# Will this change to a Trainium2 kernel pass its check?

The kernel runs 3 model parts in a row (starcoder3, gmlpb, pe) on the 8 cores of one Trainium2 chip. It is written with Tile and Bass and kept as a source tree under src/, which a build step joins into one file. The check builds it, runs it in the instruction-level simulator with the race detector on, and compares the outputs with a reference. The source before the change passes.

## The change

~~~diff
--- a/src/gmlp/order.py
+++ b/src/gmlp/order.py
@@ -4,10 +4,10 @@
 from src.star.order import fill
 def run(s):
     ring, big = s.banks.ring(1, 2), s.banks.ring(3, 4)
-    x, ready = s.y0[:64, :512], s.m["y0", 0]
+    x, ready = s.y0[:64, :512], list(s.m["y0", 0])
     for b in (0, 1):
         enter.norm_in(s, b, x, ready)
-        fill(s, 2 if b else 5)
+        fill(s, 2 if b else 3)
         enter.turn(s, b, ring)
         enter.project(s, b, big)
         if b == 0:
@@ -23,12 +23,11 @@
         if b == 0:
             plan.load_win1(s, (3,), s.m["gate"])
             plan.load_rest1(s)
-            down.pull(s, 0, 4, 1)
         fill(s, 2)
         out = (s.gX, s.y1)[b]
         ready = [gate.leave(s, b, ring, x, out)]
         if b == 0:
-            down.own(s, 0, 4, 1)
+            down.own(s, 0, 64, 80, s.down_ring, s.act)
             down.send_rows(s, 0)
             s.sp.wait(win0_over, (s.pe, s.pe.n))
             eplan.load(s, ("w_k",), None)
--- a/src/gmlp/pos.py
+++ b/src/gmlp/pos.py
@@ -9,7 +9,7 @@
             last = pe.e.transpose(half(ps)[:, r * 128 : (r + 1) * 128], s.wpos_raw[:, p, r * 128 : (r + 1) * 128], s.c["ident"])
         done = pe.mark(last)
         reads.append(done)
-        clock.wait(done, s.m["residual_sent"], s.m["h_read"])
+        clock.wait(done, s.m["residual_sent"], s.m["h_read"], s.m["folded", 0])
         out, src = s.posT[b][:, :, p * 128 : (p + 1) * 128], half(ps)[:, :512].rearrange("p (r q) -> p r q", r=4)
         mark = clock.mark(clock.e.copy(out, src) if clock is s.act else clock.e.tensor_copy(out, src))
         ring.give(i, mark)
--- a/src/pe/order.py
+++ b/src/pe/order.py
@@ -10,11 +10,12 @@
     enter.own_columns(s, s.pid["pool"])
     plan.store_y1(s)
     enter.normalise(s, [B(i) for i in (1, 2, 3, 4)])
-    down.pull(s, 1, 0, 5)
+    down.pull(s)
     big, small = B(1, 2), B(3, 4)
     for n in ("w_k", "w_q", "w_v"):
         qkv.evacuate(s, n, qkv.block(s, n, big), big, small)
     qkv.turn_v(s, small)
+    down.send(s, 3)
     sr, tr, mr = B(1, 2), B(3, 4), B(5)
     for u in range(9):
         if u < 6:
@@ -29,20 +30,21 @@
     attend.send(s)
     fill(s, 99)
     s.m["down_over"] = [(s.pe, s.pe.n)]
-    down.own(s, 1, 0, 5)
+    down.own_pulled(s)
     down.send_rows(s, 1)
-    for j in (3, 4, 5):
-        down.send_group2(s, j, s.m["emixall"])
     for t in range(3):
         out.tile(s, t, B(1, 2))
     out.send_stats(s)
-    down.own_block(s, 3, B(0), s.act)
-    down.own_block(s, 4, B(5), s.act)
+    down.send(s, 4)
+    down.own(s, 3, 0, 80, B(0), s.act)
     out.normalise(s, B(3))
-    down.own_block(s, 5, B(0), s.act)
+    down.send(s, 5, after=s.m["eh2"])
+    down.own(s, 4, 0, 80, B(0), s.act)
     down.send_rows(s, 2)
     mlp.up(s, B(1, 2, 3))
     out.send_residual(s)
     mlp.down(s, B(4, 5, 6, 7))
+    down.own(s, 5, 0, 80, B(0), s.act)
+    down.send_rows(s, 3)
     mlp.own(s, B(1, 2))
 
--- a/src/schedule.py
+++ b/src/schedule.py
@@ -50,7 +50,7 @@
 def finish(s, done):
     s.pool.wait(*s.exchange.last, *s.exchange.reads)
     s.pool.mark(s.pool.e.nop())
-    shown = {"all2": s.all2, "out1": s.out1, **{("all0", g): t for g, t in enumerate(s.all0)}}
+    shown = {"all2": s.all2, "out1": s.out1, **{("all0", r): t for r, t in enumerate(s.all0)}}
     for key, t in shown.items():
         count, n = s.m[key]
         done[count.sem, n] = [t[:, :]]
@@ -59,9 +59,9 @@
         done[e.sem, e.n] = []
     done[s.act.sem, s.act.n] = rest + [b[:] for b in s.arena.banks]
 def store(nc, s, outs):
-    for g, (f, n) in enumerate(down.GROUPS):
-        nc.sync.dma_start(out=outs[0][:, f * 512 : (f + n) * 512], in_=s.all0[g][:, :])
-        if g == 0:
+    for r, (f, n) in enumerate(down.ROWS):
+        nc.sync.dma_start(out=outs[0][:, f * 512 : (f + n) * 512], in_=s.all0[r][:, :])
+        if r == 0:
             nc.sync.dma_start(out=outs[1], in_=s.out1[:, :])
     nc.sync.dma_start(out=outs[2], in_=s.all2[:, :])
 
--- a/src/star/down.py
+++ b/src/star/down.py
@@ -3,17 +3,18 @@
 from src.common.plan import region
 from src.star.config import N, CHUNKS, TILES, D
 GROUPS = ((0, 1), (1, 2), (3, 3))
+ROWS = ((0, 1), (1, 2), (3, 2), (5, 1))
 def place(s):
     s.wd = region(s, "B").take("wd", [128, 6, D])
     e = region(s, "E")
     one = e.take("part1", [128, TILES, 1024])
     s.bd80 = region(s, "E").take("bd80", [80, D])
     s.part = [region(s, "E", 10240).take("part0", [128, TILES, 512]), one, e.take("part2", [128, TILES, 1536])]
-    at = 25600
-    s.red = [region(s, "E", at).take("red0", [80, 512]), region(s, "E", at + 1024).take("red1", [80, 1024])]
+    s.red = region(s, "E", 25600).take("red", [80, 1024])
+    s.got0 = region(s, "G", s.xown_byte).take("got0", [80, 8, 512])
+    s.got = region(s, "D").take("got", [80, 8, 1536])
     s.y0 = region(s, "C").take("y0", [80, D])
-    s.got = region(s, "D").take("got", [80, 8, 1536])
-    s.all0 = [s.nc.dram_tensor(f"all0_{g}", [640, 512 * n], s.y0.dtype) for g, (_, n) in enumerate(GROUPS)]
+    s.all0 = [s.nc.dram_tensor(f"all0_{r}", [640, 512 * n], s.y0.dtype) for r, (_, n) in enumerate(ROWS)]
 def load(s, after):
     s.m["bd80"] = s.stream.load(s.bd80, s.ins[N + "b_down"].partition_broadcast(80), after)
     s.m["wd"] = s.stream.slices(s.wd, rows(s.ins[N + "w_down"]), 1)
@@ -35,41 +36,45 @@
         pe.wait(s.m["wd"][k])
         last = pe.e.matmul(ps, lhsT=s.hid[:, k, t * 128 : (t + 1) * 128], rhs=s.wd[:, k, j * 512 : (j + 1) * 512], start=k == 0, stop=k == 5)
     done = pe.mark(last)
-    over = (s.m["mixall_read"], s.m.get("x2b"), s.m.get(("part_read", 0)) if g == 2 else None)
+    over = (s.m["mixall_read"], s.m.get("x2b"), s.m["part_sent", 0] if g == 2 else None)
     clock.wait(done, *over)
     out = s.part[g][:, t, at : at + 512]
     mark = clock.mark(clock.e.copy(out, ps) if clock is s.act else clock.e.tensor_copy(out, ps))
     ring.give(b, mark)
     s.m.setdefault(("partial", g), {})[j, t] = mark
-def signal(s, g, t0, n):
-    s.m["ready", g, t0] = s.exchange.signal(f"rdy{g}_{t0}", [m for (_, t), m in s.m["partial", g].items() if t0 <= t < t0 + n])
-def pull(s, g, t0, n):
-    s.pool.wait(*s.m["mixall_read"], *s.m.get("red_free", []))
-    done, read = s.exchange.pull(f"dn{g}_{t0}", s.red[g][16 * t0 : 16 * (t0 + n)], s.part[g][:, t0 : t0 + n], "R (S p) i f -> S (i p) f", s.m["ready", g, t0])
-    s.m.setdefault(("sum", g), []).append(done)
-    s.m.setdefault(("part_read", g), []).append(read)
-def own(s, g, t0, n):
-    f, w = GROUPS[g]
-    p, js = slice(16 * t0, 16 * (t0 + n)), slice(f * 512, (f + w) * 512)
-    s.dve.wait(s.m["sum", g], s.m["x2b"])
+def signal(s):
+    s.m["ready"] = s.exchange.signal("rdy", list(s.m["partial", 1].values()))
+def pull(s):
+    s.m["sum"], s.m["part_read"] = s.exchange.pull("dn1", s.red, s.part[1], "R (S p) i f -> S (i p) f", s.m["ready"])
+def own_pulled(s):
+    s.dve.wait(s.m["sum"], s.m["x2b"])
     x = s.x2s.rearrange("p R f -> p (R f)")
-    mark = s.dve.mark(s.dve.e.tensor_tensor(s.y0[p, js], s.red[g][p], x[p, js], ALU.add))
-    s.m.setdefault(("y0", g), []).append(mark)
-    s.m.setdefault("red_free", []).append(mark)
-def send_group2(s, j, after):
-    at = slice(512 * (j - 3), 512 * (j - 2))
-    marks = [m for (jj, _), m in s.m["partial", 2].items() if jj == j]
-    s.m["got", j] = s.exchange.scatter(f"dn{j}", s.got[:, :, at], s.part[2][:, :, at], "R (S p) i f -> S (i p) R f", [*marks, after])
-def own_block(s, j, ring, clock):
+    mark = s.dve.mark(s.dve.e.tensor_tensor(s.y0[:, 512:1536], s.red, x[:, 512:1536], ALU.add))
+    s.m["y0", 1] = s.m["y0", 2] = mark
+def send(s, j, t0=0, n=TILES, after=None):
+    g = 2 if j else 0
+    at = slice(512 * (j - 3), 512 * (j - 2)) if j else slice(0, 512)
+    got = s.got if j else s.got0
+    marks = [m for (jj, t), m in s.m["partial", g].items() if jj == j and t0 <= t < t0 + n]
+    if (j, t0) == (0, 0):
+        marks.append(s.exchange.signal("free", [s.m["residual_sent"], *s.m["h_read"]]))
+    mark = s.exchange.scatter(f"dn{j}_{t0}", got[16 * t0 : 16 * (t0 + n), :, at], s.part[g][:, t0 : t0 + n, at], "R (S p) i f -> S (i p) R f", [*marks, after])
+    s.m.setdefault(("got", j), []).append(mark)
+    s.m.setdefault(("part_sent", g), []).append(s.exchange.read)
+def own(s, j, first, last, ring, clock):
     js = slice(j * 512, (j + 1) * 512)
-    res = (s.c["ident"][:80, :80], s.x2s.rearrange("p R f -> p (R f)")[:, js], s.m["x2b"])
-    b, ps, mark = fold(s, s.got[:, :, 512 * (j - 3) : 512 * (j - 2)], 80, s.m["got", j], ring, [res])
+    got = s.got[:, :, 512 * (j - 3) : 512 * (j - 2)] if j else s.got0
+    res = (s.c["ident"][:last, :last], s.x2s.rearrange("p R f -> p (R f)")[:last, js], s.m["x2b"])
+    b, ps, mark = fold(s, got, last, s.m["got", j], ring, [res])
     clock.wait(mark)
-    done = clock.mark(clock.e.copy(s.y0[:, js], ps) if clock is s.act else clock.e.tensor_copy(s.y0[:, js], ps))
+    out, src = s.y0[first:last, js], ps[first:last]
+    done = clock.mark(clock.e.copy(out, src) if clock is s.act else clock.e.tensor_copy(out, src))
     ring.give(b, done)
-    s.m.setdefault(("y0", 2), []).append(done)
-def send_rows(s, g):
-    f, w = GROUPS[g]
-    out = s.all0[g][:, :].rearrange("(i s p) f -> s i p f", s=8, p=16)
-    s.m["all0", g] = s.exchange.to_root(f"y0_{g}", lambda rank: out[rank], s.y0[:, f * 512 : (f + w) * 512], s.m["y0", g])
+    s.m["folded", j] = mark
+    s.m["y0", j] = [*s.m.get(("y0", j), []), done]
+def send_rows(s, r):
+    f, w = ROWS[r]
+    out = s.all0[r][:, :].rearrange("(i s p) f -> s i p f", s=8, p=16)
+    ready = [s.m["y0", j] for j in range(f, f + w)]
+    s.m["all0", r] = s.exchange.to_root(f"y0_{r}", lambda rank: out[rank], s.y0[:, f * 512 : (f + w) * 512], ready)
 
--- a/src/star/order.py
+++ b/src/star/order.py
@@ -91,7 +91,7 @@
     for t in range(5):
         for third, _ in enumerate(out.tile(s, t, wo)):
             next(s.attention, None)
-            if t >= 2 and third == 1:
+            if t in (2, 3) and third == 1:
                 norm2.turn(s, t - 2, s.flip_ring)
         norm2.send_stats(s, t)
         if t:
@@ -100,12 +100,14 @@
     attention_over = [(s.pe, s.pe.n), (s.dve, s.dve.n), (s.act, s.act.n), (s.pool, s.pool.n), *s.m["mix_read"]]
     ring = B(2, 3, 4)
     up.block(s, 0, 0, ring)
-    norm2.turn(s, 3, s.flip_ring)
+    norm2.turn(s, 2, s.flip_ring)
     norm2.normalise(s, 4)
     up.block(s, 0, 1, ring)
+    norm2.turn(s, 3, s.flip_ring)
+    up.block(s, 0, 2, ring)
     norm2.turn(s, 4, s.flip_ring)
     down.send_residual(s)
-    for m in range(2, 6):
+    for m in range(3, 6):
         up.block(s, 0, m, ring)
     down.load(s, [s.m["h2", 4], *s.m["mixall_read"], *(s.m["acc", 1, j] for j in range(3)), s.m["vT", 1], s.m["kv_read", 1]])
     gplan.load_first(s, attention_over)
@@ -116,24 +118,23 @@
         if m == 2:
             for t in range(2):
                 down.partial(s, 0, t, s.down_ring, (s.dve, s.act)[t % 2])
-            down.signal(s, 0, 0, 2)
-        if m == 3:
-            down.pull(s, 0, 0, 2)
+            down.send(s, 0, 0, 2)
     up_over = [(s.pe, s.pe.n), (s.act, s.act.n)]
     for t in (2, 3):
         down.partial(s, 0, t, s.down_ring, (s.dve, s.act)[t % 2])
-    down.signal(s, 0, 2, 2)
-    down.pull(s, 0, 2, 2)
-    gplan.load_second(s, up_over, s.m["sum", 0])
+    down.send(s, 0, 2, 2)
+    gplan.load_second(s, up_over, s.m["got", 0])
     eplan.load_early(s, up_over)
-    down.own(s, 0, 0, 4)
     s.bulk = iter([(0, 4)] + [(j, t) for j in range(1, 6) for t in range(5)])
+    fill(s, 1)
+    down.send(s, 0, 4, 1)
+    down.own(s, 0, 0, 64, s.down_ring, s.act)
 def fill(s, n):
     for _ in range(n):
         j, t = next(s.bulk, (None, None))
         if j is None:
             return
         down.partial(s, j, t, s.down_ring, s.act)
-        if (j, t) in ((0, 4), (2, 4)):
-            down.signal(s, *((0, 4, 1) if j == 0 else (1, 0, 5)))
+        if (j, t) == (2, 4):
+            down.signal(s)
 
~~~

## Review

Nothing has been printed yet beyond the change itself, which moves column block 0 from a pull with reduction to a scatter into the new tile got0 in region G and folds it on the tensor engine. The question here is where xown_byte and region occur over the whole of src/.

~~~text
$ grep -rnE 'xown_byte|h_read|residual_sent|region\(s, "[GDE]"|def region|"folded"|"x2b"|part_read|part_sent|red_free' src
src/pe/plan.py:24:    s.elm = region(s, "E", 28672).take("elm", [48, D])
src/pe/plan.py:28:    g = region(s, "G", 2304, 4864)
src/pe/plan.py:31:    q = region(s, "G", s.xown_byte, s.xown_byte + 4096)
src/pe/plan.py:32:    r = region(s, "G", s.xown_byte + 8192, s.q_byte)
src/schedule.py:31:    g = s.g = region(s, "G")
src/common/plan.py:12:def region(s, span, first=0, last=None):
src/gmlp/pos.py:12:        clock.wait(done, s.m["residual_sent"], s.m["h_read"])
src/gmlp/plan.py:8:    d = region(s, "D")
src/gmlp/plan.py:10:    old = region(s, "G", s.xown_byte)
src/gmlp/plan.py:19:    s.rows_a, s.rows_c = d.take("rows_a", [128, 1024]), region(s, "D", 28672).take("rows_c", [128, 1024])
src/gmlp/plan.py:20:    s.y1 = region(s, "D", 27648).take("y1", [64, 512])
src/star/down.py:8:    e = region(s, "E")
src/star/down.py:10:    s.bd80 = region(s, "E").take("bd80", [80, D])
src/star/down.py:11:    s.part = [region(s, "E", 10240).take("part0", [128, TILES, 512]), one, e.take("part2", [128, TILES, 1536])]
src/star/down.py:13:    s.red = [region(s, "E", at).take("red0", [80, 512]), region(s, "E", at + 1024).take("red1", [80, 1024])]
src/star/down.py:15:    s.got = region(s, "D").take("got", [80, 8, 1536])
src/star/down.py:22:    s.m["residual_sent"] = s.exchange.read
src/star/down.py:26:    s.m["x2b"] = s.dve.mark(s.dve.e.tensor_tensor(x, x, s.bd80, ALU.add))
src/star/down.py:38:    over = (s.m["mixall_read"], s.m.get("x2b"), s.m.get(("part_read", 0)) if g == 2 else None)
src/star/down.py:47:    s.pool.wait(*s.m["mixall_read"], *s.m.get("red_free", []))
src/star/down.py:50:    s.m.setdefault(("part_read", g), []).append(read)
src/star/down.py:54:    s.dve.wait(s.m["sum", g], s.m["x2b"])
src/star/down.py:58:    s.m.setdefault("red_free", []).append(mark)
src/star/down.py:65:    res = (s.c["ident"][:80, :80], s.x2s.rearrange("p R f -> p (R f)")[:, js], s.m["x2b"])
src/star/first.py:7:    f, b, d = region(s, "F"), region(s, "B"), region(s, "D")
src/star/first.py:12:    s.x80 = region(s, "D", 18432).take("x80", [80, D])
src/star/norm2.py:9:    t = region(s, "G", 2304, 2304 + 2560)
src/star/norm2.py:15:    s.h2 = region(s, "D").take("h2", [128, TILES, 8, 3, 128])
src/star/norm2.py:38:    s.m["h_read"] = [*s.m.get("h_read", []), s.exchange.read]
src/star/up.py:7:    q = region(s, "G", s.q_byte)
src/star/attend.py:11:    e = region(s, "E")
src/star/qkv.py:14:    s.x2s = region(s, "G", at).take("x2s", [80, 8, 384])
src/star/out.py:8:    s.xown_byte = g.at_ - g.first
~~~

The grep shows where regions G, D and E are taken, while the exchange object is not yet shown. The question here is which files hold the methods scatter, signal, pull and to_root, and who calls them.

~~~text
$ grep -rnE 'exchange\.|def (scatter|signal|pull|to_root|fold)|class ' src
src/pe/mlp.py:32:        s.m["egot", j] = s.exchange.scatter(f"edn{j}", s.egot[:48, :, j * 512 : (j + 1) * 512], s.epart[:, :, j * 512 : (j + 1) * 512], "R (S p) i f -> S (i p) R f", marks)
src/pe/mlp.py:46:    s.m["all2"] = s.exchange.to_root("y2", lambda rank: out[rank], s.y2, marks)
src/pe/attend.py:34:    s.m["emixall"] = s.exchange.gather("emix", s.emixall, s.emix, "R p t -> S p R t", [s.m["emix", h] for h in (0, 1)])
src/pe/out.py:26:    s.m["est"] = s.exchange.gather("est", s.egot_st, s.est, "R p i t -> S p R i t", [s.m["ex2", t] for t in range(TILES)])
src/pe/out.py:28:    s.m["ex2s"] = s.exchange.scatter("ex2", s.ex2s, s.ex2, "R (S p) i f -> S (i p) R f", [s.m["ex2", t] for t in range(TILES)])
src/pe/out.py:42:    s.m["eh2"] = s.exchange.gather("eh", s.eh2, s.ehown, "R p t -> S p R t", [mark])
src/schedule.py:51:    s.pool.wait(*s.exchange.last, *s.exchange.reads)
src/common/clock.py:1:class Count:
src/common/clock.py:10:class Clock(Count):
src/common/clock.py:27:class Ring:
src/common/arena.py:4:class Arena:
src/common/arena.py:21:class Region:
src/common/banks.py:2:class Banks:
src/common/banks.py:8:class BankRing:
src/common/stream.py:3:class Stream:
src/common/state.py:6:class State:
src/common/fold.py:1:def fold(s, got, p, arrived, ring, extra=()):
src/common/fold.py:11:def fold_halves(s, got, p, n, arrived, ring, bias):
src/common/exchange.py:7:class Exchange:
src/common/exchange.py:25:    def signal(self, name, after=()):
src/common/exchange.py:32:    def pull(self, name, out, in_, pattern, ready, **sizes):
src/common/exchange.py:42:    def scatter(self, name, out, in_, pattern, after=(), **sizes):
src/common/exchange.py:44:    def to_root(self, name, out_of, in_, after=()):
src/common/softmax.py:4:class Rings:
src/build.py:43:class Module:
src/build.py:112:            self.edit(n.lineno, line.index(n.name.encode(), line.index(b"class " if isinstance(n, ast.ClassDef) else b"def ", n.col_offset) + 4), n.name, self.prefix + n.name)
src/gmlp/gate.py:30:    s.m["gate"] = s.exchange.scatter(f"gate{b}", s.gate, s.mixed, "R (S p) i f -> S (i p) R f", marks)
src/gmlp/gate.py:31:    s.m["mixed_free"] = [s.exchange.read]
src/gmlp/gate.py:64:        s.m["all1", first] = s.exchange.gather(f"y1_{first}", out, in_, "R (i p) f -> S (R p) i f", [ready], p=16)
src/gmlp/enter.py:58:    s.m["sv"] = s.exchange.scatter(f"sv{b}", s.sv, v, "R (i p) (S f) -> S (R p) i f", [done], p=16)
src/gmlp/enter.py:59:    s.m["v_sent"] = s.exchange.read
src/star/down.py:21:    s.m["x2s"] = s.exchange.scatter("x2", s.x2s, s.x2, "R (S p) i f -> S (i p) R f", [s.m["x2", t] for t in range(TILES)])
src/star/down.py:22:    s.m["residual_sent"] = s.exchange.read
src/star/down.py:44:def signal(s, g, t0, n):
src/star/down.py:45:    s.m["ready", g, t0] = s.exchange.signal(f"rdy{g}_{t0}", [m for (_, t), m in s.m["partial", g].items() if t0 <= t < t0 + n])
src/star/down.py:46:def pull(s, g, t0, n):
src/star/down.py:48:    done, read = s.exchange.pull(f"dn{g}_{t0}", s.red[g][16 * t0 : 16 * (t0 + n)], s.part[g][:, t0 : t0 + n], "R (S p) i f -> S (i p) f", s.m["ready", g, t0])
src/star/down.py:62:    s.m["got", j] = s.exchange.scatter(f"dn{j}", s.got[:, :, at], s.part[2][:, :, at], "R (S p) i f -> S (i p) R f", [*marks, after])
src/star/down.py:74:    s.m["all0", g] = s.exchange.to_root(f"y0_{g}", lambda rank: out[rank], s.y0[:, f * 512 : (f + w) * 512], s.m["y0", g])
src/star/first.py:53:    s.m["ln_all"] = s.exchange.gather("ln", s.ln_all, sm[:, 36:38], "R (i p) c -> S (R p) i c", [ready], p=16)
(48 lines in all)
~~~

The greps placed the transport in src/common/exchange.py and showed that got0 meets src/gmlp/plan.py line 10 in region G from xown_byte. The question here is what scatter and signal wait for, count and record as read.

~~~text
$ cat -n src/common/exchange.py | sed -n '1,80p'
1	from concourse.replica_groups import CoreAddress, get_dma_mask_from_physical, logical_to_physical_core_id
2	from src.common.clock import Count
3	from src.common.kit import ALU
4	ALL = [list(range(8))]
5	LANES = 6
6	ROOT_TOTAL = 96
7	class Exchange:
8	    def __init__(self, tc, pool):
9	        self.tc, self.pool, self.n = tc, pool, 0
10	        self.lanes = [Count(tc, f"sent{i}") for i in range(LANES)]
11	        self.last, self.reads = [None] * LANES, []
12	    def _lane(self):
13	        i = self.n % LANES
14	        self.n += 1
15	        self.pool.wait(self.last[i])
16	        return i, self.lanes[i]
17	    def _send(self, name, out, in_, after, sizes, **form):
18	        arrived = Count(self.tc, "x_" + name)
19	        barrier = {} if self.n else dict(bir_kernel_barrier=ALL)
20	        i, lane = self._lane()
21	        self.pool.wait(*after)
22	        self.pool.e.remote_dma_broadcast_einops(out, in_, arrived.sem, lane.sem, sizes=sizes or None, **form, **barrier)
23	        self.last[i] = self.read = lane.expect(self.pool.e.remote_dma_broadcast_local_sem_inc)
24	        return arrived.expect(16)
25	    def signal(self, name, after=()):
26	        arrived = Count(self.tc, "x_" + name)
27	        i, lane = self._lane()
28	        self.pool.wait(*after)
29	        ins = self.pool.e.remote_sem_update_broadcast(arrived.sem, lane.sem).ins
30	        self.last[i] = lane.expect(ins.local_sem_inc())
31	        return arrived.expect(ins.remote_sem_inc())
32	    def pull(self, name, out, in_, pattern, ready, **sizes):
33	        read = Count(self.tc, "x_" + name)
34	        i, lane = self._lane()
35	        self.pool.wait(ready)
36	        ins = self.pool.e.remote_dma_broadcast_einops(out, in_, read.sem, lane.sem, reduce=pattern, op=ALU.add, sizes=sizes or None).ins
37	        self.last[i] = lane.expect(self.pool.e.remote_dma_broadcast_local_sem_inc)
38	        self.reads.append(read.expect(ins.remote_sem_inc()))
39	        return self.last[i], self.reads[-1]
40	    def gather(self, name, out, in_, pattern, after=(), **sizes):
41	        return self._send(name, out, in_, after, sizes, repeat=pattern)
42	    def scatter(self, name, out, in_, pattern, after=(), **sizes):
43	        return self._send(name, out, in_, after, sizes, rearrange=pattern)
44	    def to_root(self, name, out_of, in_, after=()):
45	        return self._direct(name, lambda rank: [(0, out_of(rank), in_)], 16, ROOT_TOTAL, after)
46	    def to_group(self, name, parts_of, after=()):
47	        near = lambda rank: [(4 * (rank // 4) + r, out, in_) for out, in_ in parts_of(rank) for r in range(4)]
48	        n = 16 * len(near(0))
49	        return self._direct(name, near, n, n, after)
50	    def _direct(self, name, sends_of, most, total, after):
51	        arrived = Count(self.tc, "x_" + name)
52	        i, lane = self._lane()
53	        self.pool.wait(*after)
54	        local, arrivals = {}, [0] * 8
55	        for arm in self.pool.e.switch_core_id():
56	            rank, base = arm.logical % 8, arm.logical - arm.logical % 8
57	            engines = 0
58	            for to, out, in_ in sends_of(rank):
59	                phys = logical_to_physical_core_id(base + to, arm.node_id_4)
60	                peer, mask = CoreAddress.from_physical(phys), get_dma_mask_from_physical(arm.pa.phys, phys)
61	                self.pool.e.remote_dma(out, in_, arrived.sem, lane.sem, peer.pnc, peer.rid, mask)
62	                engines += mask.bit_count()
63	                if rank not in local:
64	                    arrivals[to] += mask.bit_count()
65	            local[rank] = engines
66	            if engines < most:
67	                self.pool.e.nop().then_inc(lane.sem, most - engines)
68	            if total == ROOT_TOTAL and rank:
69	                self.pool.e.nop().then_inc(arrived.sem, total)
70	        assert all(a == total or not a for a in arrivals), arrivals
71	        self.last[i] = self.read = lane.expect(most)
72	        return arrived.expect(total)
~~~

The greps placed the tiles of the second phase in src/gmlp/plan.py. The question here is which tiles that file lays on region G from xown_byte.

~~~text
$ cat -n src/gmlp/plan.py | sed -n '1,80p'
1	from src.common.kit import BF, F32, rows
2	from src.common.plan import region
3	from src.gmlp.config import N
4	def place(s):
5	    f, c, a = region(s, "F"), region(s, "C", 6144), region(s, "A")
6	    s.win = [f.take("win0", [128, 4, 3072]), a.take("win1", [128, 4, 3072])]
7	    s.wout = [c.take("wout0", [128, 12, 512]), a.take("wout1", [128, 12, 512])]
8	    d = region(s, "D")
9	    s.wpos_raw = d.take("wpos_raw", [128, 4, 512])
10	    old = region(s, "G", s.xown_byte)
11	    s.posT = [old.take(f"posT{b}", [128, 4, 512]) for b in (0, 1)]
12	    s.gX = d.take("gX", [64, 512], F32)
13	    s.gxn, s.ghT = d.take("gxn", [64, 512]), d.take("ghT", [128, 4, 64])
14	    s.uv = d.take("uv", [128, 1536])
15	    s.sv, s.mixed = d.take("sv", [128, 4, 192]), d.take("mixed", [128, 4, 192])
16	    s.gate, s.gpT = d.take("gate", [64, 8, 192]), d.take("gpT", [128, 12, 64])
17	    s.gs = [d.take(f"gs{b}", [128, 192]) for b in (0, 1)]
18	    s.bs = [d.take(f"bs{b}", [128, 192]) for b in (0, 1)]
19	    s.rows_a, s.rows_c = d.take("rows_a", [128, 1024]), region(s, "D", 28672).take("rows_c", [128, 1024])
20	    s.y1 = region(s, "D", 27648).take("y1", [64, 512])
21	    s.gsm, s.gtmp = d.take("gsm", [128, 48], F32), d.take("gtmp", [64, 512], F32)
22	    s.bin_rows, s.bout_rows = [s.rows_a, s.rows_c], [s.rows_a[96:97, :512], s.rows_a[96:97, 512:]]
23	def load_first(s, after):
24	    st, ins = s.stream, s.ins
25	    s.m["win", 0] = st.slices(s.win[0], rows(ins[N + "w_in0"]), 1, after)
26	    s.m["wout", 0] = st.slices(s.wout[0], rows(ins[N + "w_out0"]), 6)
27	def _rows(s, out, b):
28	    return [s.stream.load(out[32 * i : 32 * i + 1, :], b[i * 1024 : (i + 1) * 1024].unsqueeze(0)) for i in range(3)]
29	def load_second(s, up_over, quiet):
30	    st, ins = s.stream, s.ins
31	    s.sp.wait(*up_over)
32	    s.m["bin", 0] = _rows(s, s.rows_a, ins[N + "b_in0"])
33	    s.sp.wait(*quiet)
34	    s.m["wpos", 0] = st.load(s.wpos_raw, rows(ins[N + "w_pos0"]))
35	    s.m["bout"] = [st.load(s.bout_rows[b], ins[N + f"b_out{b}"].unsqueeze(0)) for b in (0, 1)]
36	    s.m["gsbs"] = []
37	    for b in (0, 1):
38	        s.m["gsbs"] += [st.load(s.gs[b], ins[N + f"g_s{b}"].partition_broadcast(128)), st.load(s.bs[b], ins[N + f"b_s{b}"].partition_broadcast(128))]
39	    load_win1(s, (0, 1), None)
40	def load_win1(s, ks, after):
41	    s.sp.wait(after)
42	    w = rows(s.ins[N + "w_in1"])
43	    for k in ks:
44	        s.m.setdefault(("win", 1), []).append(s.stream.load(s.win[1][:, k : k + 1], w[:, k : k + 1]))
45	def load_rest1(s):
46	    s.m["bin", 1] = _rows(s, s.rows_c, s.ins[N + "b_in1"])
47	    s.m["wpos", 1] = s.stream.load(s.wpos_raw, rows(s.ins[N + "w_pos1"]), s.m["pos_turned", 0])
48	    s.m["wout", 1] = s.stream.slices(s.wout[1], rows(s.ins[N + "w_out1"]), 6)
~~~

The greps showed that src/star/out.py line 8 sets xown_byte from the next free address of a region. The question here is what lies in region G from that byte.

~~~text
$ cat -n src/star/out.py | sed -n '1,60p'
1	from concourse import bass
2	from src.common.kit import ALU, ACT, rows
3	from src.common.plan import region
4	from src.star.config import N, TILES
5	def place(s):
6	    c, g = region(s, "C"), s.g
7	    s.wo = c.take("wo", [128, 24, 384])
8	    s.xown_byte = g.at_ - g.first
9	    s.xown = g.take("xown", [128, TILES, 384])
10	    s.x2 = g.take("x2", [128, TILES, 384])
11	    tail = region(s, "F", 24 * 1024)
12	    s.bo = tail.take("bo", [1, 384])
13	    s.junk = tail.take("junk", [128, 384])
14	def load(s, pid):
15	    st, x = s.stream, s.ins[N + "x"].rearrange("(t p) n -> p t n", p=128)
16	    s.m["xown"] = st.load(s.xown, x[:, :, bass.ds(pid * 384, 384)])
17	    s.m["bo"] = st.load(s.bo, s.ins[N + "b_o"].unsqueeze(0))
18	    s.m["wo"] = st.slices(s.wo, rows(s.ins[N + "w_o"]), 12)
19	def tile(s, t, ring):
20	    pe, dve, act = s.pe, s.dve, s.act
21	    b, ps = ring.take(pe)
22	    pe.wait(s.m["bo"], s.m["ones"])
23	    pe.e.matmul(ps[:, :384], lhsT=s.c["ones"][:1, :], rhs=s.bo, start=True, stop=False)
24	    pe.wait(s.m["mixall", t])
25	    for k in range(24):
26	        pe.wait(s.m["wo"][k])
27	        last = pe.e.matmul(ps[:, :384], lhsT=s.mixall[t][:, k // 3, k % 3], rhs=s.wo[:, k], start=False, stop=k == 23)
28	        if k % 8 == 7 and k < 23:
29	            yield
30	    done = pe.mark(last)
31	    st = s.norm_st[:, t]
32	    dve.wait(done, s.m["xown"])
33	    x2 = dve.mark(dve.e.scalar_tensor_tensor(s.x2[:, t], ps[:, :384], 1.0, s.xown[:, t], ALU.mult, ALU.add, accum_out=st[:, 0:1]))
34	    ring.give(b, x2)
35	    act.wait(x2, s.m.get(("x2", t - 1)))
36	    s.m["x2", t] = act.mark(act.e.activation(s.junk, s.x2[:, t], ACT.Square, accum_out=st[:, 1:2]))
37	    yield
~~~

The greps showed that src/star/norm2.py leaves the mark h_read. The question here is which tile of region G its send reads.

~~~text
$ cat -n src/star/norm2.py | sed -n '1,70p'
1	from src.common import norm
2	from src.common.banks import half
3	from src.common.clock import Ring
4	from src.common.kit import F32, ALU
5	from src.common.plan import region
6	from src.common.vectors import col
7	from src.star.config import N, TILES, D
8	def place(s):
9	    t = region(s, "G", 2304, 2304 + 2560)
10	    s.norm_st = t.take("norm_st", [128, TILES, 2], F32)
11	    s.norm_got = [t.take(f"norm_got{i}", [128, 8, 2], F32) for i in range(TILES)]
12	    s.norm_c = [t.take(f"norm_c{i}", [128, 7], F32) for i in range(TILES)]
13	    s.hn = Ring([t.take(f"hn{i}", [128, 384]) for i in range(2)])
14	    s.hown = [s.g.take(f"hown{i}", [128, 3, 128]) for i in range(TILES)]
15	    s.h2 = region(s, "D").take("h2", [128, TILES, 8, 3, 128])
16	def send_stats(s, t):
17	    s.m["stats", t] = s.exchange.gather(f"st{t}", s.norm_got[t], s.norm_st[:, t], "R p t -> S p R t", [s.m["x2", t]])
18	def normalise(s, t):
19	    dve, c = s.dve, s.norm_c[t]
20	    norm.finish1(s, s.norm_got[t], c, D, s.m["stats", t])
21	    slot, hn = s.hn.take(dve)
22	    mark = dve.mark(dve.e.tensor_scalar(hn, s.x2[:, t], c[:, 0:1], c[:, 3:4], ALU.subtract, ALU.mult))
23	    s.m["hn", t] = (slot, hn, mark)
24	def turn(s, t, ring):
25	    pe = s.pe
26	    slot, hn, mark = s.m["hn", t]
27	    b, ps = ring.take(pe)
28	    pe.wait(mark)
29	    for m in range(3):
30	        last = pe.e.transpose(half(ps)[:, m * 128 : (m + 1) * 128], hn[:, m * 128 : (m + 1) * 128], s.c["ident"])
31	    done = pe.mark(last)
32	    s.hn.give(slot, done)
33	    s.dve.wait(done)
34	    for m in range(3):
35	        mark = s.dve.mark(s.dve.e.tensor_scalar(s.hown[t][:, m], half(ps)[:, m * 128 : (m + 1) * 128], col(s, N + "g_m", m), col(s, N + "b_m", m), ALU.mult, ALU.add))
36	    ring.give(b, mark)
37	    s.m["h2", t] = s.exchange.gather(f"h{t}", s.h2[:, t], s.hown[t], "R p h t -> S p R h t", [mark])
38	    s.m["h_read"] = [*s.m.get("h_read", []), s.exchange.read]
~~~

src/gmlp/plan.py lines 10 and 11 lay posT0 and posT1 from xown_byte, which the change also gives to got0; signal and scatter each make an arrival count per name and also use one of six lane counts. The question here is whether the transposition of the position weights is issued before own(s, 0, 64, 80) in src/gmlp/order.py.

~~~text
$ cat -n src/gmlp/order.py | sed -n '1,60p'
1	from src.gmlp import enter, gate, plan, pos
2	from src.pe import plan as eplan
3	from src.star import down
4	from src.star.order import fill
5	def run(s):
6	    ring, big = s.banks.ring(1, 2), s.banks.ring(3, 4)
7	    x, ready = s.y0[:64, :512], s.m["y0", 0]
8	    for b in (0, 1):
9	        enter.norm_in(s, b, x, ready)
10	        fill(s, 2 if b else 5)
11	        enter.turn(s, b, ring)
12	        enter.project(s, b, big)
13	        if b == 0:
14	            win0_over = (s.pe, s.pe.n)
15	        pos.turn(s, b, ring, s.act)
16	        enter.send_side(s, b)
17	        if b == 0:
18	            plan.load_win1(s, (2,), s.m["sv"])
19	        else:
20	            eplan.load(s, ("w_q",), s.m["sv"])
21	        fill(s, 3)
22	        gate.mix(s, b, big)
23	        if b == 0:
24	            plan.load_win1(s, (3,), s.m["gate"])
25	            plan.load_rest1(s)
26	            down.pull(s, 0, 4, 1)
27	        fill(s, 2)
28	        out = (s.gX, s.y1)[b]
29	        ready = [gate.leave(s, b, ring, x, out)]
30	        if b == 0:
31	            down.own(s, 0, 4, 1)
32	            down.send_rows(s, 0)
33	            s.sp.wait(win0_over, (s.pe, s.pe.n))
34	            eplan.load(s, ("w_k",), None)
35	        x = out
36	    eplan.load(s, ("w_v",), s.m["gate"])
37	    gate.send(s, ready[0])
38	    eplan.load(s, ("w_o", "w_up", "w_down"), s.m["all1", 0])
39	    eplan.load_scales(s)
40	    s.m["block1_over"] = [(s.pe, s.pe.n), (s.dve, s.dve.n), (s.act, s.act.n)]
~~~

The diff added a wait on the mark of folded 0 in src/gmlp/pos.py, and own in src/star/down.py overwrites that mark at each fold of block 0. The grep showed fold at line 1 of src/common/fold.py. The question here is which slices of its argument got the fold reads, on which engine, and what its mark stands for.

~~~text
$ cat -n src/common/fold.py | sed -n '1,40p'
1	def fold(s, got, p, arrived, ring, extra=()):
2	    pe, n, ident = s.pe, got.shape[2], s.c["ident"]
3	    b, ps = ring.take(pe)
4	    for lhsT, rhs, ready in extra:
5	        pe.wait(ready)
6	        pe.e.matmul(ps[:p, :n], lhsT=lhsT, rhs=rhs, start=lhsT is extra[0][0], stop=False)
7	    pe.wait(arrived)
8	    for r in range(8):
9	        last = pe.e.matmul(ps[:p, :n], lhsT=ident[:p, :p], rhs=got[:p, r], start=not extra and r == 0, stop=r == 7)
10	    return b, ps[:p, :n], pe.mark(last)
11	def fold_halves(s, got, p, n, arrived, ring, bias):
12	    pe, ident = s.pe, s.c["ident"]
13	    ones, row, ready = bias
14	    b, ps = ring.take(pe)
15	    pe.wait(ready)
16	    for h in range(2):
17	        pe.e.matmul(ps[64 * h : 64 * h + p, :n], lhsT=ones, rhs=row[:, h * n : (h + 1) * n], start=True, stop=False)
18	    pe.wait(*arrived)
19	    for r in range(8):
20	        for h in range(2):
21	            last = pe.e.matmul(ps[64 * h : 64 * h + p, :n], lhsT=ident[:p, :p], rhs=got[:p, r, h * n : (h + 1) * n], start=False, stop=r == 7)
22	    return b, ps, pe.mark(last)
~~~

src/gmlp/order.py turns the weights at line 15 and own(s, 0, 64, 80) replaces the own(s, 0, 4, 1) of listed line 31, at line 30 of the changed file; fold reads got[:p] of partitions 0 to 79, and pos.py writes posT on the engine passed as clock. The question here is how src/common/arena.py names the tiles of overlapping regions.

~~~text
$ cat -n src/common/arena.py | sed -n '1,60p'
1	from src.common.kit import BF, F32, KB
2	SBUF_BYTES = 206 * KB
3	WIDTH = {BF: 2, F32: 4}
4	class Arena:
5	    def __init__(self, nc, stack):
6	        self.nc, self.placed, self.names = nc, [], set()
7	        self.start = (nc.sbuf_base + 31) // 32 * 32
8	        self.slab = stack.enter_context(nc.sbuf_tensor("slab", [128, SBUF_BYTES // 2], BF))
9	        assert nc.sbuf_base >= self.start + SBUF_BYTES
10	        self.banks = [stack.enter_context(nc.psum_tensor(f"bank{i}", [128, 512], F32)) for i in range(8)]
11	    def at(self, name, byte, shape, dtype=BF):
12	        n = WIDTH[dtype]
13	        for s in shape[1:]:
14	            n *= s
15	        assert byte % 32 == 0 and byte + n <= SBUF_BYTES, (name, byte, n)
16	        assert name not in self.names, name
17	        self.names.add(name)
18	        t = self.nc.alloc_sbuf_tensor_at(name, list(shape), dtype, offset=self.start + byte)
19	        self.placed.append(t)
20	        return t[tuple(slice(None) for _ in shape)]
21	class Region:
22	    def __init__(self, arena, first, last):
23	        self.arena, self.first, self.last, self.at_ = arena, first, last, first
24	    def take(self, name, shape, dtype=BF):
25	        n = WIDTH[dtype]
26	        for s in shape[1:]:
27	            n *= s
28	        t = self.arena.at(name, self.at_, shape, dtype)
29	        self.at_ += (n + 31) // 32 * 32
30	        assert self.at_ <= self.last, (name, self.at_, self.last)
31	        return t
32	    def reset(self):
33	        self.at_ = self.first
~~~

src/gmlp/order.py calls gate.mix and gate.leave between the turning of the weights and the second fold. The question here is which engine in src/gmlp/gate.py reads posT and waits for its marks before that fold.

~~~text
$ cat -n src/gmlp/gate.py | sed -n '1,70p'
1	from src.common.banks import half
2	from src.common.kit import ALU, ACT
3	from src.common.vectors import col
4	from src.gmlp.config import N, P
5	def mix(s, b, ring):
6	    dve, pe, act = s.dve, s.pe, s.act
7	    full = [128, 4, 192]
8	    dve.wait(s.m["sv"], *s.m["gsbs"])
9	    dve.wait(dve.mark(dve.e.tensor_tensor(s.sv, s.sv, s.gs[b].unsqueeze(1).to_broadcast(full), ALU.mult)))
10	    ready = dve.mark(dve.e.tensor_tensor(s.sv, s.sv, s.bs[b].unsqueeze(1).to_broadcast(full), ALU.add))
11	    pe.wait(ready, *s.m["posT", b])
12	    marks = []
13	    for two in range(2):
14	        i, ps = ring.take(pe)
15	        for p in (2 * two, 2 * two + 1):
16	            o = ps[:, 192 * (p % 2) : 192 * (p % 2) + 192]
17	            for r in range(4):
18	                last = pe.e.matmul(o, lhsT=s.posT[b][:, r, p * 128 : (p + 1) * 128], rhs=s.sv[:, r], start=r == 0, stop=r == 3)
19	        done = pe.mark(last)
20	        clock = dve if two else act
21	        clock.wait(done, *s.m.get("mixed_free", []))
22	        for p in (2 * two, 2 * two + 1):
23	            o, bias = ps[:, 192 * (p % 2) : 192 * (p % 2) + 192], col(s, N + f"b_pos{b}", p)
24	            if clock is act:
25	                mark = act.mark(act.e.activation(s.mixed[:, p], o, ACT.Identity, bias=bias, scale=1.0))
26	            else:
27	                mark = dve.mark(dve.e.tensor_scalar(s.mixed[:, p], o, bias, None, ALU.add))
28	        ring.give(i, mark)
29	        marks.append(mark)
30	    s.m["gate"] = s.exchange.scatter(f"gate{b}", s.gate, s.mixed, "R (S p) i f -> S (i p) R f", marks)
31	    s.m["mixed_free"] = [s.exchange.read]
32	def leave(s, b, ring, x, out):
33	    dve, pe, act = s.dve, s.pe, s.act
34	    u, gate, thirds = s.uv[:P, :], s.gate.rearrange("p R f -> p (R f)"), []
35	    dve.wait(s.m["gate"], s.m["gelu"])
36	    for j in range(3):
37	        c = slice(512 * j, 512 * j + 512)
38	        mark = dve.mark(dve.e.tensor_tensor(u[:, c], u[:, c], gate[:, c], ALU.mult))
39	        i, ps = ring.take(pe)
40	        pe.wait(mark)
41	        for k in range(4):
42	            last = pe.e.transpose(half(ps)[:, k * 64 : (k + 1) * 64], u[:, (4 * j + k) * 128 : (4 * j + k + 1) * 128], s.c["ident"][:P, :P])
43	        done = pe.mark(last)
44	        act.wait(done)
45	        thirds.append(act.mark(act.e.copy(s.gpT[:, 4 * j : 4 * j + 4], half(ps)[:, :256].rearrange("p (k t) -> p k t", k=4))))
46	        ring.give(i, thirds[-1])
47	    s.m["uv_free"] = [done, s.m["v_sent"]]
48	    i, ps = ring.take(pe)
49	    pe.wait(s.m["wout", b], s.m["bout"])
50	    pe.e.matmul(ps[:P, :], lhsT=s.c["ones"][96:97, :P], rhs=s.bout_rows[b], start=True, stop=False)
51	    for k in range(12):
52	        pe.wait(thirds[k // 4])
53	        o = ps[64 * (k % 2) : 64 * (k % 2) + 64, :]
54	        last = pe.e.matmul(o, lhsT=s.gpT[:, k], rhs=s.wout[b][:, k], start=k == 1, stop=k >= 10)
55	    done = pe.mark(last)
56	    dve.wait(done)
57	    dve.wait(dve.mark(dve.e.tensor_tensor(s.gtmp, ps[:P, :], x, ALU.add)))
58	    mark = dve.mark(dve.e.tensor_tensor(out, s.gtmp, ps[P:, :], ALU.add))
59	    ring.give(i, mark)
60	    return mark
61	def send(s, ready):
62	    for first, n in ((0, 3), (3, 1)):
63	        out, in_ = s.all1[:, first : first + n], s.y1[16 * first : 16 * (first + n)]
64	        s.m["all1", first] = s.exchange.gather(f"y1_{first}", out, in_, "R (i p) f -> S (R p) i f", [ready], p=16)
~~~

src/gmlp/gate.py line 11 makes the tensor engine wait for posT before mix, so the later fold of got0 comes after the overwrite. The question here is where alloc_sbuf_tensor_at and its overlap rule are described.

~~~text
$ grep -rnE 'alloc_sbuf_tensor_at|clobber|now another|other tensor|different tensor|overwritten' lib/concourse
(library or docs, not printed)
~~~

The lib grep pointed to lib/concourse/bass_interp_rust.pyi line 462. The question here is what the simulator there does with a read of bytes that another tensor wrote.

~~~text
$ cat -n lib/concourse/bass_interp_rust.pyi | sed -n '445,485p'
(library or docs, not printed)
~~~

The stub's note on check_uninitialized_reads says that by default a read raises where it finds unwritten bytes or bytes whose latest writer is another tensor; a run that does not test its data values goes without this check. The remaining weight lies on got0 and posT0 sharing bytes of region G. The question here is whether the fold of rows 64 to 79 is reported as a read of another tensor's bytes.

## Verdict

1. The change replaces the pull of block 0 into red0 (region E) by scatters into got0, 80 x 8 x 512 two-byte values, 8192 bytes per partition, at G from xown_byte.
2. got0 covers xown, x2 and the start of hown0 (3840 + 3840 + 512 bytes); the signal "free" awaits residual_sent and h_read and reaches each core, so these are closed.
3. posT0 also starts at xown_byte (gmlp/plan.py lines 10 and 11), with 4096 bytes, which are R = 0 to 3 of got0.
4. The added wait in pos.py takes the mark of the first fold, own(0, 0, 64), which reads partitions 0 to 63.
5. own(0, 64, 80) is issued after pos.turn, gate.mix and gate.leave of b = 0, and its fold reads got0[:80].
6. gate.py line 11 makes the tensor engine await posT first, so the order is fixed and no race arises.
7. The fold meets bytes last written through posT0, and by default the simulator raises on another tensor's bytes (the stub's check). This weighs most and fires.

Forecast: bad read.

## The check

~~~text
tile_stack_starcoder3_gmlpb_pe.py: 39 modules, 1658 lines
E   concourse.bass_interp.WorkerFailure: Worker process crashed during simulation: 1 (exit code 1), 2 (exit code 1), 3 (exit code 1), 4 (exit code 1), 5 (exit code 1), 6 (exit code 1), 7 (exit code 1), 8 (exit code 1)
E   Worker 1 raised RuntimeError: Attempt to read data for sbuf tensor timed_kernel/got0_204 (id: 109) accessed memory that's potentially conflicting with
E     - timed_kernel/posT0_212 (debug: Some(OpDebugInfo(OpDebugInfoData { op_name: None, tensorizer_id: None, filename: Some("tile_stack_starcoder3_gmlpb_pe.py"), lineno: Some(93), bass_funcname: Some("common_arena__Arena.at"), kernel_name: Some("test_tile_stack_starcoder3_gmlpb_pe:timed_kernel"), 
E    [len(self.mem_ids) = 194]
E   caused by RuntimeError: in instruction I-19953: OpDebugInfo(OpDebugInfoData { op_name: None, tensorizer_id: None, filename: Some("tile_stack_starcoder3_gmlpb_pe.py"), lineno: Some(569), bass_funcname: Some("common_fold__fold"), kernel_name: Some("test_tile_stack_starcoder3_gmlpb_pe:timed_kernel"), 
E   (The other workers' errors are in this exception's `raised`, and on stderr.)
1 failed
~~~

## Finding the cause

The run answered the question: worker 1 stopped in fold, as a read of got0 met bytes of posT0. Changing the order should cure this without new memory. The question here is whether the fold of rows 64 to 79 issued before pos.turn lets the changed kernel pass.

The message names a read of got0 in fold that meets bytes of posT0. src/star/down.py places got0 at G from xown_byte, 8192 bytes, and src/gmlp/plan.py lines 10 and 11 place posT0 at the same byte, 4096 bytes, so posT0 covers got0[:, 0:4]. The added wait in src/gmlp/pos.py takes s.m["folded", 0], which at b = 0 is the mark of own(s, 0, 0, 64). pos.turn then writes posT0. The change issues own(s, 0, 64, 80) in src/gmlp/order.py after gate.leave, and fold reads got[:80] for all eight r, so it meets posT0. With both tiles left where they are, issuing the fold of rows 64 to 79 before pos.turn puts its read ahead of the overwrite, and also makes its mark the one that pos.py awaits.

~~~diff
--- a/src/gmlp/order.py
+++ b/src/gmlp/order.py
@@ -12,6 +12,7 @@
         enter.project(s, b, big)
         if b == 0:
             win0_over = (s.pe, s.pe.n)
+            down.own(s, 0, 64, 80, s.down_ring, s.act)
         pos.turn(s, b, ring, s.act)
         enter.send_side(s, b)
         if b == 0:
@@ -27,7 +28,6 @@
         out = (s.gX, s.y1)[b]
         ready = [gate.leave(s, b, ring, x, out)]
         if b == 0:
-            down.own(s, 0, 64, 80, s.down_ring, s.act)
             down.send_rows(s, 0)
             s.sp.wait(win0_over, (s.pe, s.pe.n))
             eplan.load(s, ("w_k",), None)
~~~

The check likely passes: both folds of got0 are issued before posT0 is written, pos.py awaits the second fold's mark, and send_rows(s, 0) still follows with both y0 marks. A second fault in the moved folds of src/pe/order.py is the remaining risk.

~~~text
tile_stack_starcoder3_gmlpb_pe.py: 39 modules, 1658 lines
Relative error of output 0 in the simulator: 5.265e-03
Relative error of output 1 in the simulator: 7.726e-03
Relative error of output 2 in the simulator: 8.421e-03
1 passed
~~~

The fix was run again with one part left out at a time (lines of the changed kernel):
- src/gmlp/order.py:15: needed; without it: E   concourse.bass_interp.WorkerFailure: Worker process crashed during simulation: 1 (exit code 1), 2 (exit code 1), 3 (exit code 1), 4 (exit code 1), 5 (exit code 1), 6 (exit code 1), 7 (exit code 1)
- src/gmlp/order.py:30: needed; without it: E   concourse.bass_interp.WorkerFailure: Worker process crashed during simulation: 1 (exit code 1), 2 (exit code 1), 3 (exit code 1), 4 (exit code 1), 5 (exit code 1), 6 (exit code 1), 7 (exit code 1)

## Why

src/star/down.py places got0 in region G at xown_byte, where src/gmlp/plan.py also places posT0; posT0 covers got0[:, 0:4]. In the changed src/gmlp/order.py, pos.turn at b = 0 writes posT0 after awaiting the mark of own(s, 0, 0, 64). The later own(s, 0, 64, 80) folds got0[:80], so it reads got0 bytes that posT0 has overwritten. The run stopped in fold, naming got0 and posT0. With only that call moved before pos.turn, the check passed; the move changed both the issue order and the mark awaited in pos.py, and the runs do not separate the two.

In the failing order one fold of the shared bytes was issued after posT0 overwrote them; in the source before the change and in the version that passed, the earlier tiles' reads of those bytes came before posT0 was written.

Read before the verdict: src/common/exchange.py:1-80, src/gmlp/plan.py:1-80, src/star/out.py:1-60, src/star/norm2.py:1-70, src/gmlp/order.py:1-60, src/common/fold.py:1-40, src/common/arena.py:1-60, src/gmlp/gate.py:1-70, lib/concourse/bass_interp_rust.pyi:445-485.
